# Will this change to a Trainium2 kernel pass its check?

The kernel runs 3 model parts in a row (whispd, granmoe, helium) on the 8 cores of one Trainium2 chip. It is written with Tile and Bass and kept as a source tree under src/, which a build step joins into one file. The check builds it, runs it in the instruction-level simulator with the race detector on, and compares the outputs with a reference. The source before the change passes.

## The change

~~~diff
--- a/src/common/exchange.py
+++ b/src/common/exchange.py
@@ -1,27 +1,33 @@
+from contextlib import contextmanager
 from concourse import bass, mybir
 from concourse.replica_groups import get_hbm_peer
 from src.common.dt import GROUP
-def broadcast(k, dst, src, stream=None, **pattern):
-    with k.tc.collective(replica_groups=GROUP, shared_outs=[dst], sems=1, stream=stream) as cc:
-        inc = cc.remote_dma_broadcast_einops(dst, src, remote_sem=cc.sems[0], **pattern)
-        cc.wait_inc(cc.sems[0], inc, acquire=[dst])
-def all_gather(k, dst, src, pattern, stream=None):
-    broadcast(k, dst, src, stream, repeat=pattern)
-def all_to_all(k, dst, src, pattern, stream=None):
-    broadcast(k, dst, src, stream, rearrange=pattern)
-def to_pair(k, stream, sends):
-    dsts = [dst for dst, _, _ in sends]
-    with k.tc.collective(replica_groups=GROUP, shared_outs=dsts, sems=1, stream=stream) as cc:
-        sem = cc.sems[0]
-        for arm in k.tc.SwitchCoreId([mybir.EngineType.Pool], n=128):
+class Exchange:
+    def __init__(self, cc, dsts):
+        self.cc, self.dsts = cc, dsts
+    def broadcast(self, src, hold=False, **pattern):
+        [dst] = self.dsts
+        inc = self.cc.remote_dma_broadcast_einops(dst, src, remote_sem=self.cc.sems[0], **pattern)
+        self.cc.wait_inc(self.cc.sems[0], inc, acquire=[dst], block_collective=hold)
+    def gather(self, src, pattern, hold=False):
+        self.broadcast(src, hold, repeat=pattern)
+    def scatter(self, src, pattern, hold=False):
+        self.broadcast(src, hold, rearrange=pattern)
+    def to_pair(self, tc, srcs, engines):
+        sem = self.cc.sems[0]
+        for arm in tc.SwitchCoreId([mybir.EngineType.Pool], n=128):
             peer = get_hbm_peer(arm.pa)
-            cc.remote_dma_fused([
+            self.cc.remote_dma_fused([
                 bass.RemoteDMATransfer(
-                    dma_engine_mask=engines & peer.peer_dma_mask,
+                    dma_engine_mask=mask & peer.peer_dma_mask,
                     srcs=[src],
                     dsts=[bass.Dst(dst, rid=peer.peer_routing_id, pnc=peer.peer_pid, write_sem=sem.sem)],
                 )
-                for dst, src, engines in sends
+                for dst, src, mask in zip(self.dsts, srcs, engines, strict=True)
             ])
-        cc.wait_inc(sem, sum(e.bit_count() for _, _, e in sends), acquire=dsts)
+        self.cc.wait_inc(sem, sum(e.bit_count() for e in engines), acquire=self.dsts)
+@contextmanager
+def opened(k, *dsts, stream=None):
+    with k.tc.collective(replica_groups=GROUP, shared_outs=list(dsts), sems=1, stream=stream) as cc:
+        yield Exchange(cc, list(dsts))
 
--- a/src/common/stream.py
+++ b/src/common/stream.py
@@ -5,10 +5,6 @@
     buf: str
     src: object
     part: object = slice(None)
-def pieces(buf, src, width=256):
-    for at in range(0, src.shape[2], width):
-        cols = slice(at, at + width)
-        yield Load(buf, src[:, :, cols], (slice(None), slice(None), cols))
 class Gate(NamedTuple):
     mark: str
 class Stream:
--- a/src/common/transpose.py
+++ b/src/common/transpose.py
@@ -1,5 +1,5 @@
-def blocks(k, out, x, which, rows):
-    x = x[:rows, :].rearrange("t (p c) -> t c p", p=128)
+def blocks(k, out, x, which, rows, major="p"):
+    x = x[:rows, :].rearrange("t (p c) -> t c p" if major == "p" else "t (c p) -> t c p", p=128)
     for i, c in enumerate(which):
         k.nc.tensor.transpose(out[:, i, :rows], x[:, c, :], k["ident"][:rows, :rows])
 
--- a/src/granmoe/loads.py
+++ b/src/granmoe/loads.py
@@ -1,4 +1,4 @@
-from src.common.stream import Gate, Load, pieces
+from src.common.stream import Gate, Load
 def loads(k, parts):
     names = {"g": "gate", "u": "up", "d": "down"}
     for part in parts.split():
@@ -6,7 +6,7 @@
             yield Gate(part[1:-1])
             continue
         src = k.ins[f"granmoe_w_{names[part[0]]}"][int(part[1]), :, :].rearrange("(k p) f -> p k f", p=128)
-        yield from pieces("w" + part, src)
+        yield Load("w" + part, src)
 def gates(k):
     yield Load("gates", k.ins["granmoe_gates"][:, :])
 
--- a/src/granmoe/plan.py
+++ b/src/granmoe/plan.py
@@ -16,7 +16,7 @@
     *[Buf(f"ehT{i}", (128, FT, T), BF16, "g_exp", "g_exp") for i in range(2)],
     Buf("yb", (T, D), BF16, "g_exp", "g_mix"),
     Buf("y5", (128, DT, 24), BF16, "g_mix", "g_mix"),
-    Buf("rx5", (128, 8, DT * 24), BF16, "g_exp", "h_in"),
+    Buf("rx5", (128, 8, DT * 24), BF16, "w_sum", "h_in"),
     Buf("rx6", (128, D), BF16, "g_exp", "h_mix"),
     Buf("sel16", (T, ROWS), BF16, "w_in", "g_mix"),
     Buf("sum16", (128, ROWS), BF16, "w_in", "h_mix"),
--- a/src/granmoe/result.py
+++ b/src/granmoe/result.py
@@ -1,15 +1,10 @@
 from src.common.dt import ALU, F32
-from src.common.exchange import all_gather, all_to_all
 from src.granmoe.config import DT, MIX, ROWS
-def hand_over(k, tokens, bank):
-    n = 24
-    ps = k.banks.tile(bank, (128, DT, n), F32, "y5_ps")
+def tokens(k, which, bank):
+    ps = k.banks.tile(bank, (128, DT, 24), F32, "y5_ps")
     for c in range(DT):
-        k.nc.tensor.matmul(ps[:, c, :], k["yb"][:, c * 128:(c + 1) * 128], k["ident"][:, tokens], start=True, stop=True)
+        k.nc.tensor.matmul(ps[:, c, :], k["yb"][:, c * 128:(c + 1) * 128], k["ident"][:, which], start=True, stop=True)
     k.nc.vector.tensor_copy(k["y5"][:], ps[:])
-    all_gather(k, k["rx5"][:], k["y5"][:].rearrange("p c t -> p (c t)"), "R p n -> S p R n")
-def scatter(k):
-    all_to_all(k, k["rx6"][:], k["yb"][:], "R (S t) d -> S (R t) d", "side")
 def rows(k, bank):
     for n in range(2):
         cols = slice(n * 512, (n + 1) * 512)
@@ -18,7 +13,6 @@
         for lo, hi in ((0, 512),) if n == 0 else ((512, 768), (768, 1024)):
             x = k["x16"][:, lo % 768:lo % 768 + hi - lo]
             k.nc.vector.scalar_tensor_tensor(k["y16"][:, lo:hi], ps[:, lo - 512 * n:hi - 512 * n], MIX, x, ALU.mult, ALU.add)
-def gather(k):
-    all_gather(k, k["rx7"][:], k["y16"][:], "R t d -> S (R t) d", "side")
+def store(k):
     k.nc.sync.dma_start(out=k.outs[1][:, :], in_=k["rx7"][:])
 
--- a/src/helium/out.py
+++ b/src/helium/out.py
@@ -1,6 +1,5 @@
 from concourse import bass
 from src.common.dt import ALU, F32
-from src.common.exchange import all_gather
 from src.common.gemm import chain
 from src.helium.config import B, D, DT, E, G, OUT
 def run(k):
@@ -11,6 +10,6 @@
     first = k.ids.dve % 4 * OUT
     x = k["hxn"][:].rearrange("b c f -> b (c f)")[:, bass.ds(first, OUT)]
     nc.vector.tensor_tensor(k["hy"][:], y[:], x, ALU.add)
-    all_gather(k, k["rx9"][:], k["hy"][:], "R b c -> S b R c")
-    nc.sync.dma_start(out=k.outs[2][:, :], in_=k["rx9"][:].rearrange("b r c -> b (r c)"))
+def store(k):
+    k.nc.sync.dma_start(out=k.outs[2][:, :], in_=k["rx9"][:].rearrange("b r c -> b (r c)"))
 
--- a/src/schedule.py
+++ b/src/schedule.py
@@ -2,7 +2,8 @@
 from src.common import consts, ids, norms, stream, vectors, warm
 from src.common.background import Background
 from src.common.dt import ACT
-from src.common.exchange import all_gather
+from src.common.exchange import opened
+from src.common.stream import Gate
 from src.granmoe import config as gconfig, enter as genter, experts, loads as gloads, plan as gplan, result as gresult, select
 from src.helium import attn, config as hconfig, enter as henter, loads as hloads, out, past, plan as hplan, qkv as hqkv, rope
 from src.whispd import config as wconfig, cross_attn, enter, ffn, loads as wloads, masks, memory, out_proj, plan, qkv, result, self_attn
@@ -16,15 +17,20 @@
     return [*small, *plan.BUFS, *gplan.BUFS, *hplan.BUFS]
 def loads(k):
     yield from wloads.loads(k)
+    yield Gate("mix1")
     yield from hloads.past(k)
-    yield from hloads.weights(k, "kv")
+    yield Gate("keys")
     yield from wloads.second(k)
+    yield Gate("mix2")
     for group in hconfig.VECTORS:
         yield from vectors.loads(k, group)
     yield from gloads.gates(k)
     yield from hloads.trig(k)
-    yield from gloads.loads(k, "g0 u0 d0 g1 u1 d1 g2 u2 d2 g3 u3 d3")
-    yield from hloads.weights(k, "qo")
+    yield from gloads.loads(k, "g0 u0 d0")
+    yield from hloads.weights(k, "k")
+    yield Gate("low")
+    yield from gloads.loads(k, "g1 u1 d1 g2 u2 d2 g3 u3 d3")
+    yield from hloads.weights(k, "vqo")
 def setup(k):
     k.ids = ids.Ids(k.nc)
     k.vec = vectors.Vectors(k, GROUPS)
@@ -33,90 +39,112 @@
     k.nc.scalar.preload_act_table_set(norms.TABLES)
     consts.make(k)
     ids.load(k)
-    warm.run(k, 16, 7)
     k.vec.widen(wconfig.VECTORS[0])
 def late_setup(k):
     g = k.nc.gpsimd
     masks.run(k)
     qkv.set_ones(k, k["v1"])
     g.memset(k["pT1"][:, :, 96:], 0.0)
-    memory.twice(k)
     qkv.set_ones(k, k["cv0"])
     for m in ("mix1", "mix2"):
         g.memset(k[m][64:128, 1, :], 0.0)
+    memory.twice(k)
     enter.residual(k)
+def self_attention(k, bg):
+    with opened(k, k["rx1"][:]) as x:
+        late_setup(k)
+        k.stage("w_qkv")
+        qkv.run(k)
+        k.stage("w_self")
+        self_attn.run(k, bg)
+        k.stage("w_mix1")
+        x.gather(k["mix1"][:], "R p a t -> S p R a t")
+    with opened(k, *memory.key_parts(k, 1), stream="keys") as x:
+        bg.step(7)
+        x.to_pair(k.tc, memory.key_parts(k, 0), memory.ENGINES)
+    k.vec.widen(wconfig.VECTORS[2], 6)
+    k.nc.gpsimd.memset(k["pT2"][:, :, 96:], 0.0)
+def cross_attention(k, bg):
+    with opened(k, *memory.value_parts(k, 1), stream="values") as x:
+        def fill():
+            bg.drain()
+            x.to_pair(k.tc, memory.value_parts(k, 0), memory.ENGINES)
+        k.stage("w_out1")
+        out_proj.run(k, "mix1", "rx1", "woA", "woB", "xb1", "x_1", "h2", "h2T", "whispd_g_c", "whispd_b_c", fill)
+    with opened(k, k["rx2"][:]) as x:
+        k.stage("w_cq")
+        cross_attn.queries(k)
+        select.run(k)
+        k.stage("w_cross")
+        cross_attn.run(k)
+        k.stage("w_mix2")
+        x.gather(k["mix2"][:], "R p a t -> S p R a t")
+    past.zeros(k)
+    past.run(k, (4, 5), (0, 1))
+    warm.run(k, 6, 6)
+def feed_forward(k):
+    with opened(k, k["rx3"][:]) as x:
+        k.stage("w_out2")
+        out_proj.run(k, "mix2", "rx2", "wcoA", "wcoB", "xb2", "x_2", "h3", "h3T", "whispd_g_m", "whispd_b_m", lambda: past.run(k, (6,), (2,)))
+        k.nc.scalar.preload_act_table(ACT.Gelu_apprx_tanh)
+        k.stage("w_up")
+        ffn.up(k)
+        k.nc.scalar.preload_act_table_set(norms.TABLES)
+        k.stage("w_down")
+        ffn.down(k)
+        k.stage("w_sum")
+        x.gather(k["part"][:LOW, :], "R p d -> S p R d", hold=True)
+    with opened(k, k["rx3b"][:], stream="side") as x:
+        x.gather(k["part"][LOW:, :], "R p d -> S p R d")
+    k.vec.widen(hconfig.VECTORS[0], 2)
+    rope.make(k, 3)
+    warm.run(k, 12, 0)
 def whispd(k):
     bg = Background(memory.units(k))
     enter.run(k)
     k.vec.widen(wconfig.VECTORS[1], 4)
-    late_setup(k)
-    k.stage("w_qkv")
-    qkv.run(k)
-    k.stage("w_self")
-    self_attn.run(k, bg)
-    k.stage("w_mix1")
-    all_gather(k, k["rx1"][:], k["mix1"][:], "R p a t -> S p R a t")
-    bg.step(7)
-    memory.send_keys(k)
-    k.vec.widen(wconfig.VECTORS[2])
-    k.nc.gpsimd.memset(k["pT2"][:, :, 96:], 0.0)
-    select.run(k)
-    k.stage("w_out1")
-    def fill():
-        bg.drain()
-        memory.send_values(k)
-    out_proj.run(k, "mix1", "rx1", "woA", "woB", "xb1", "x_1", "h2", "h2T", "whispd_g_c", "whispd_b_c", fill)
-    k.stage("w_cq")
-    cross_attn.queries(k)
-    k.stage("w_cross")
-    cross_attn.run(k)
-    k.stage("w_mix2")
-    all_gather(k, k["rx2"][:], k["mix2"][:], "R p a t -> S p R a t")
-    past.zeros(k)
-    past.run(k, (4, 5), (0, 1))
-    k.stage("w_out2")
-    out_proj.run(k, "mix2", "rx2", "wcoA", "wcoB", "xb2", "x_2", "h3", "h3T", "whispd_g_m", "whispd_b_m", lambda: past.run(k, (6,), (2,)))
-    k.nc.scalar.preload_act_table(ACT.Gelu_apprx_tanh)
-    k.stage("w_up")
-    ffn.up(k)
-    k.nc.scalar.preload_act_table_set(norms.TABLES)
-    k.stage("w_down")
-    ffn.down(k)
-    k.stage("w_sum")
-    all_gather(k, k["rx3"][:], k["part"][:LOW, :], "R p d -> S p R d")
-    all_gather(k, k["rx3b"][:], k["part"][LOW:, :], "R p d -> S p R d", "side")
-    k.vec.widen(hconfig.VECTORS[0], 2)
-    rope.make(k, 3)
-    warm.run(k, 6, 0)
+    self_attention(k, bg)
+    cross_attention(k, bg)
+    feed_forward(k)
 def granmoe(k):
-    k.stage("g_in")
-    genter.run(k, (6, 7))
-    k.stage("g_exp")
-    experts.run(k, lambda: genter.token_norms(k, 4))
-    k.stage("g_mix")
-    gresult.hand_over(k, hconfig.ROWS, 0)
+    with opened(k, k["rx5"][:]) as x:
+        k.stage("g_in")
+        genter.run(k, (6, 7))
+        k.stage("g_exp")
+        experts.run(k, lambda: genter.token_norms(k, 4))
+        k.stage("g_mix")
+        gresult.tokens(k, hconfig.ROWS, 0)
+        x.gather(k["y5"][:].rearrange("p c t -> p (c t)"), "R p n -> S p R n", hold=True)
+    with opened(k, k["rx6"][:], stream="side") as x:
+        x.scatter(k["yb"][:], "R (S t) d -> S (R t) d")
     k.nc.scalar.preload_act_table_set(norms.TABLES)
     result.high(k, 1)
     result.rows(k, 2)
     genter.own_rows(k, 3)
-    gresult.scatter(k)
 def helium(k):
-    k.stage("h_in")
-    henter.run(k)
-    henter.token_norms(k)
-    k.stage("h_qkv")
-    hqkv.run(k)
-    gresult.rows(k, 6)
-    gresult.gather(k)
-    k.stage("h_attn")
-    attn.run(k)
-    k.stage("h_mix")
-    all_gather(k, k["rx8"][:], k["hmix"][:], "R p n -> S p R n")
+    with opened(k, k["rx7"][:], stream="side") as x:
+        k.stage("h_in")
+        henter.run(k)
+        henter.token_norms(k)
+        k.stage("h_qkv")
+        hqkv.run(k)
+        gresult.rows(k, 6)
+        x.gather(k["y16"][:], "R t d -> S (R t) d")
+    with opened(k, k["rx8"][:]) as x:
+        k.stage("h_attn")
+        attn.run(k)
+        k.stage("h_mix")
+        x.gather(k["hmix"][:], "R p n -> S p R n")
+    gresult.store(k)
     henter.natural(k)
-    k.stage("h_out")
-    out.run(k)
+    warm.run(k, 8, 1)
+    with opened(k, k["rx9"][:]) as x:
+        k.stage("h_out")
+        out.run(k)
+        x.gather(k["hy"][:], "R b c -> S b R c")
+    out.store(k)
 def run(k):
-    with k.tc.manual_schedule(engines={EngineType.PE, EngineType.Activation, EngineType.DVE}):
+    with k.tc.manual_schedule(engines={EngineType.PE, EngineType.Activation, EngineType.DVE, EngineType.Pool}):
         setup(k)
         whispd(k)
         granmoe(k)
--- a/src/whispd/config.py
+++ b/src/whispd/config.py
@@ -18,6 +18,6 @@
 VECTORS = [
     Group("vec_in", tuple(Vec(f"whispd_{n}", D) for n in ("g_a", "b_a"))),
     Group("vec_qk", tuple(Vec(f"whispd_b_{n}", COLS, "r") for n in ("q", "k", "ck", "cq"))),
-    Group("vec_w", tuple(Vec(f"whispd_{n}", D) for n in ("g_c", "b_c", "g_m", "b_m", "b_up"))),
+    Group("vec_w", tuple(Vec(f"whispd_{n}", D, "c") for n in ("g_c", "b_c", "g_m", "b_m", "b_up"))),
 ]
 
--- a/src/whispd/cross_attn.py
+++ b/src/whispd/cross_attn.py
@@ -22,7 +22,9 @@
         k = self.k
         s = k.banks.tile(2 * (self.scored % 2), (HALF, 2, 512), F32, "s2_ps")
         for n in range(2):
-            k.nc.tensor.matmul(s[:, n, :384], head(k, "cqA", "cqB", h), keys(k, h, j, n * 384, 384), start=True, stop=True)
+            mm = k.nc.tensor.matmul(s[:, n, :384], head(k, "cqA", "cqB", h), keys(k, h, j, n * 384, 384), start=True, stop=True)
+            if j:
+                k.marks.setdefault("keys", mm)
         k.nc.vector.reduce_max(self.part[:, self.scored:self.scored + 1], s[:, :, :384], axis=XY)
         self.scored += 1
         if j:
--- a/src/whispd/enter.py
+++ b/src/whispd/enter.py
@@ -3,12 +3,12 @@
 from src.common.consts import eps
 from src.common.dt import ACT, ALU, BF16, F32
 from src.whispd.config import HALF, LN_EPS
-def turn(k, h, hT, gain, bias, banks, rows):
+def turn(k, h, hT, gain, bias, banks, rows, major="p"):
     for j in range(2):
         which = range(3 * j, 3 * j + 3)
         t = k.banks.tile(banks[j], (128, 3, rows * len(h)), BF16, "hT_ps")
         for n, one in enumerate(h):
-            transpose.blocks(k, t[:, :, n * rows:(n + 1) * rows], one, which, rows)
+            transpose.blocks(k, t[:, :, n * rows:(n + 1) * rows], one, which, rows, major)
         for i, c in enumerate(which):
             g, b = k.vec.col(gain, c), k.vec.col(bias, c)
             if j:
--- a/src/whispd/ffn.py
+++ b/src/whispd/ffn.py
@@ -5,7 +5,7 @@
     nc = k.nc
     for m in range(KT):
         ps = k.banks.tile(m, (128, HALF), F32, "up_ps")
-        chain(k, ps[:], ((k["wup"][:, c, m::KT], k["h3T"][:, c, :]) for c in range(KT)))
+        chain(k, ps[:], ((k["wup"][:, c, m * 128:(m + 1) * 128], k["h3T"][:, c, :]) for c in range(KT)))
         nc.scalar.activation(k["hidT"][:, m, :], ps[:], ACT.Gelu_apprx_tanh, bias=k.vec.col("whispd_b_up", m))
     nc.gpsimd.tensor_tensor(k["xb3"][:], k["x_2"][:], k["bdown_row"][:], ALU.add)
     nc.gpsimd.tensor_scalar(k["xb3"][:], k["xb3"][:], 0.25, None, ALU.mult)
--- a/src/whispd/loads.py
+++ b/src/whispd/loads.py
@@ -1,5 +1,5 @@
 from src.common import vectors
-from src.common.stream import Load, pieces
+from src.common.stream import Load
 from src.whispd.config import COLS, HALF, KT, LOW, VECTORS
 def wide(w):
     return w[:, :].rearrange("(p c) n -> p c n", c=KT)
@@ -31,12 +31,12 @@
     for part, src in zip("AB", heads(w["o"])):
         yield Load(f"wo{part}", src)
     yield from vectors.loads(k, later)
-    yield Load("wcq", wide(w["cq"]))
+    yield Load("wcq", rows(w["cq"]))
 def second(k):
     yield row(k, "co", HALF)
     for part, src in zip("AB", heads(k.ins["whispd_w_co"])):
-        yield from pieces(f"wco{part}", src)
+        yield Load(f"wco{part}", src)
     yield row(k, "down", HALF)
-    yield from pieces("wup", wide(k.ins["whispd_w_up"]))
-    yield from pieces("wdown", wide(k.ins["whispd_w_down"]))
+    for n in ("up", "down"):
+        yield Load(f"w{n}", rows(k.ins[f"whispd_w_{n}"]))
 
--- a/src/whispd/memory.py
+++ b/src/whispd/memory.py
@@ -1,6 +1,5 @@
 from src.common import transpose
 from src.common.dt import ACT, BF16, F32
-from src.common.exchange import to_pair
 from src.common.gemm import chain
 from src.whispd.config import COLS, E, KT
 from src.whispd.qkv import make_values
@@ -44,9 +43,9 @@
         values(k, i, RING[ring % 4])
         ring += 1
         yield
-def send_keys(k):
-    to_pair(k, "keys", [(k[f"ck{n}1"][:], k[f"ck{n}0"][:], e) for n, e in (("A", 0x00FF), ("B", 0xFF00))])
-def send_values(k):
-    parts = ((slice(0, 3), 0x00FF), (slice(3, 6), 0xFF00))
-    to_pair(k, "values", [(k["cv1"][:, s, :, :], k["cv0"][:, s, :, :], e) for s, e in parts])
+ENGINES = (0x00FF, 0xFF00)
+def key_parts(k, j):
+    return [k[f"ck{n}{j}"][:] for n in "AB"]
+def value_parts(k, j):
+    return [k[f"cv{j}"][:, s, :, :] for s in (slice(0, 3), slice(3, 6))]
 
--- a/src/whispd/out_proj.py
+++ b/src/whispd/out_proj.py
@@ -22,5 +22,5 @@
         norms.row_stats(k, k[x][:, cols], 1, stats, n)
     fill()
     norms.center(k, k[h][:], k[x][:], stats[:], mv[:], rstd[:], eps(k, LN_EPS, HALF))
-    turn(k, [k[h]], k[hT], gain, bias, (2, 3), HALF)
+    turn(k, [k[h]], k[hT], gain, bias, (2, 3), HALF, "c")
 
~~~

## Review

The diff adds Gate("keys"), Gate("mix1"), Gate("mix2") and Gate("low") to loads in src/schedule.py and removes pieces from src/common/stream.py. How is a Gate turned into a wait, on which queue do the loads run, and what happens if the mark does not exist yet?

~~~text
$ cat -n src/common/stream.py | sed -n '1,70p'
1	from typing import NamedTuple
2	from src.common import order
3	RING = 24
4	class Load(NamedTuple):
5	    buf: str
6	    src: object
7	    part: object = slice(None)
8	def pieces(buf, src, width=256):
9	    for at in range(0, src.shape[2], width):
10	        cols = slice(at, at + width)
11	        yield Load(buf, src[:, :, cols], (slice(None), slice(None), cols))
12	class Gate(NamedTuple):
13	    mark: str
14	class Stream:
15	    def __init__(self, k, loads):
16	        self.k, self.loads, self.next, self.count = k, list(loads), 0, 0
17	        self.held = None
18	        self.sems = [k.tc.alloc_semaphore(f"load{i}") for i in range(RING)]
19	    def advance(self):
20	        k = self.k
21	        while self.next < len(self.loads):
22	            one = self.loads[self.next]
23	            if isinstance(one, Gate):
24	                if one.mark not in k.marks:
25	                    return
26	                self.held = k.marks[one.mark]
27	                self.next += 1
28	                continue
29	            if not k.arena.open(one.buf):
30	                return
31	            first = self.next
32	            while self.next < len(self.loads) and getattr(self.loads[self.next], "buf", None) == one.buf:
33	                self.next += 1
34	            self.issue(self.loads[first:self.next])
35	    def issue(self, parts):
36	        k, sem = self.k, self.sems[self.count % RING]
37	        self.count += 1
38	        tile = k[parts[0].buf]
39	        with k.tc.tile_critical(name=f"load_{parts[0].buf}", done={(sem, 16 * len(parts)): [tile[:]]}) as section:
40	            for one in parts:
41	                k.nc.sync.dma_start(out=tile[one.part], in_=one.src).then_inc(sem, 16)
42	        if self.held is not None:
43	            order.after(k, section, self.held, "loads wait for the exchange")
44	            self.held = None
~~~

A Gate stops the stream until its mark is in k.marks, and the next section on the sync queue is ordered after the held instruction; the ring holds 24 semaphores (stream.py lines 3, 18, 23-27, 42-44). Which lines set k.marks, call advance or define stages, and does any line set mix1, mix2, keys and low?

~~~text
$ grep -rnE 'marks|advance\(|\.held|def stage|Gate\(|order\.after|LOW\b|k\.stage|\"mix[12]\"|\"low\"' src
src/schedule.py:9:from src.whispd.config import LOW
src/schedule.py:32:    k.stage("w_in")
src/schedule.py:45:    for m in ("mix1", "mix2"):
src/schedule.py:53:    k.stage("w_qkv")
src/schedule.py:55:    k.stage("w_self")
src/schedule.py:57:    k.stage("w_mix1")
src/schedule.py:58:    all_gather(k, k["rx1"][:], k["mix1"][:], "R p a t -> S p R a t")
src/schedule.py:64:    k.stage("w_out1")
src/schedule.py:68:    out_proj.run(k, "mix1", "rx1", "woA", "woB", "xb1", "x_1", "h2", "h2T", "whispd_g_c", "whispd_b_c", fill)
src/schedule.py:69:    k.stage("w_cq")
src/schedule.py:71:    k.stage("w_cross")
src/schedule.py:73:    k.stage("w_mix2")
src/schedule.py:74:    all_gather(k, k["rx2"][:], k["mix2"][:], "R p a t -> S p R a t")
src/schedule.py:77:    k.stage("w_out2")
src/schedule.py:78:    out_proj.run(k, "mix2", "rx2", "wcoA", "wcoB", "xb2", "x_2", "h3", "h3T", "whispd_g_m", "whispd_b_m", lambda: past.run(k, (6,), (2,)))
src/schedule.py:80:    k.stage("w_up")
src/schedule.py:83:    k.stage("w_down")
src/schedule.py:85:    k.stage("w_sum")
src/schedule.py:86:    all_gather(k, k["rx3"][:], k["part"][:LOW, :], "R p d -> S p R d")
src/schedule.py:87:    all_gather(k, k["rx3b"][:], k["part"][LOW:, :], "R p d -> S p R d", "side")
src/schedule.py:92:    k.stage("g_in")
src/schedule.py:94:    k.stage("g_exp")
src/schedule.py:96:    k.stage("g_mix")
src/schedule.py:104:    k.stage("h_in")
src/schedule.py:107:    k.stage("h_qkv")
src/schedule.py:111:    k.stage("h_attn")
src/schedule.py:113:    k.stage("h_mix")
src/schedule.py:116:    k.stage("h_out")
src/common/ctx.py:8:        self.marks = {}
src/common/ctx.py:11:    def stage(self, name):
src/common/ctx.py:13:        self.stream.advance()
src/common/stream.py:12:class Gate(NamedTuple):
src/common/stream.py:17:        self.held = None
src/common/stream.py:19:    def advance(self):
src/common/stream.py:24:                if one.mark not in k.marks:
src/common/stream.py:26:                self.held = k.marks[one.mark]
src/common/stream.py:42:        if self.held is not None:
src/common/stream.py:43:            order.after(k, section, self.held, "loads wait for the exchange")
src/common/stream.py:44:            self.held = None
src/common/vectors.py:22:    def staged(self):
(61 lines in all)
~~~

The printed lines cover 40 of 61, and show k.marks created at ctx.py line 8 and stage advancing the stream at ctx.py line 13; the setters of mix1, mix2 and low were not among them. Which lines set marks, and which use wcq, wup, wdown, h2T and h3T?

~~~text
$ grep -rnE 'marks\b|wcq|wup|wdown|h2T|h3T|hidT|vec\.col|def (wide|rows|heads)|manual_schedule' src
src/schedule.py:68:    out_proj.run(k, "mix1", "rx1", "woA", "woB", "xb1", "x_1", "h2", "h2T", "whispd_g_c", "whispd_b_c", fill)
src/schedule.py:78:    out_proj.run(k, "mix2", "rx2", "wcoA", "wcoB", "xb2", "x_2", "h3", "h3T", "whispd_g_m", "whispd_b_m", lambda: past.run(k, (6,), (2,)))
src/schedule.py:119:    with k.tc.manual_schedule(engines={EngineType.PE, EngineType.Activation, EngineType.DVE}):
src/common/ctx.py:8:        self.marks = {}
src/common/stream.py:24:                if one.mark not in k.marks:
src/common/stream.py:26:                self.held = k.marks[one.mark]
src/common/vectors.py:49:    def widen(self, group, bank=None):
src/whispd/cross_attn.py:11:        project(k, ps[:], k["wcq"], cols, k["h2T"], slice(0, HALF))
src/whispd/cross_attn.py:12:        k.nc.vector.tensor_scalar(k[name][:], ps[:], k.vec.col("whispd_b_cq", j, rows), None, ALU.add)
src/whispd/result.py:13:def rows(k, bank):
src/whispd/plan.py:27:    Buf("h2T", (128, KT, HALF), BF16, "w_out1", "w_cq"),
src/whispd/plan.py:28:    *[Buf(n, (128, KT, COLS), BF16, "w_in", {"wcq": "w_cq", "wck": "w_out1", "wcv": "w_cross"}[n]) for n in ("wcq", "wck", "wcv")],
src/whispd/plan.py:48:    Buf("h3T", (128, KT, HALF), BF16, "w_out2", "w_up"),
src/whispd/plan.py:50:    Buf("wup", (128, KT, D), BF16, "w_in", "w_up"),
src/whispd/plan.py:51:    Buf("wdown", (128, KT, D), BF16, "w_in", "w_down"),
src/whispd/plan.py:52:    Buf("hidT", (128, KT, HALF), BF16, "w_up", "w_down"),
src/whispd/enter.py:13:            g, b = k.vec.col(gain, c), k.vec.col(bias, c)
src/whispd/memory.py:19:        k.nc.scalar.activation(k["ckA0"][:, cols], ps[:], ACT.Identity, bias=k.vec.col("whispd_b_ck"))
src/whispd/memory.py:26:    k.nc.gpsimd.tensor_copy(k["bck2"][0:64, :], k.vec.col("whispd_b_ck", 1, 64))
src/whispd/memory.py:27:    k.nc.gpsimd.tensor_copy(k["bck2"][64:128, :], k.vec.col("whispd_b_ck", 1, 64))
src/whispd/ffn.py:8:        chain(k, ps[:], ((k["wup"][:, c, m::KT], k["h3T"][:, c, :]) for c in range(KT)))
src/whispd/ffn.py:9:        nc.scalar.activation(k["hidT"][:, m, :], ps[:], ACT.Gelu_apprx_tanh, bias=k.vec.col("whispd_b_up", m))
src/whispd/ffn.py:16:        chain(k, ps[:], ((k["hidT"][:, m, :], k["wdown"][:, m, cols]) for m in range(KT)))
src/whispd/out_proj.py:20:        k.marks.setdefault(mark, first)
src/whispd/loads.py:4:def wide(w):
src/whispd/loads.py:6:def rows(w):
src/whispd/loads.py:10:def heads(w):
src/whispd/loads.py:34:    yield Load("wcq", wide(w["cq"]))
src/whispd/loads.py:40:    yield from pieces("wup", wide(k.ins["whispd_w_up"]))
src/whispd/loads.py:41:    yield from pieces("wdown", wide(k.ins["whispd_w_down"]))
src/whispd/qkv.py:23:        nc.vector.tensor_scalar(k["q" + part][:], ps[:, :HALF], k.vec.col("whispd_b_q", i, rows), None, ALU.add)
src/whispd/qkv.py:24:        nc.vector.tensor_scalar(k["k" + part][:], ps[:, HALF:], k.vec.col("whispd_b_k", i, rows), None, ALU.add)
src/granmoe/experts.py:16:    t = k.banks.tile(4 + i, (128, FT, T), BF16, "hidT_ps")
src/granmoe/result.py:13:def rows(k, bank):
src/granmoe/enter.py:14:                k.marks.setdefault("low", sums(k, ps[:, i, h, :], k["rx3"], 3 * j + i, h, LOW))
src/granmoe/enter.py:21:    g = k.vec.cols("granmoe_g_m", tiles.start, tiles.stop)
src/helium/enter.py:16:        gain = k.vec.cols("helium_g_a", h * UNIQUE, (h + 1) * UNIQUE).rearrange("p (c o) -> p c o", o=1).to_broadcast([128, UNIQUE, B])
~~~

Marks are set at src/whispd/out_proj.py line 20 and src/granmoe/enter.py line 14 ("low"); the hunk on cross_attn.py adds "keys". Hazards so far: the new row layout of wcq, wup, wdown, and gates that wait in a circle. How do rows, wide and heads lay out a weight, and which loads precede each gate?

~~~text
$ cat -n src/whispd/loads.py | sed -n '1,45p'
1	from src.common import vectors
2	from src.common.stream import Load, pieces
3	from src.whispd.config import COLS, HALF, KT, LOW, VECTORS
4	def wide(w):
5	    return w[:, :].rearrange("(p c) n -> p c n", c=KT)
6	def rows(w):
7	    return w[:, :].rearrange("(k p) n -> p k n", p=128)
8	def row(k, name, parts=128):
9	    return Load(f"b{name}_row", k.ins[f"whispd_b_{name}"][:].partition_broadcast(parts))
10	def heads(w):
11	    w = w[:, :].rearrange("(g j) n -> j g n", j=COLS)
12	    return w[:128], w[128:]
13	def loads(k):
14	    w = {n: k.ins[f"whispd_w_{n}"] for n in ("q", "k", "v", "o", "cq", "ck", "cv")}
15	    x, mem = k.ins["whispd_x"], rows(k.ins["whispd_mem"])
16	    inward, qk, later = VECTORS
17	    yield Load("x2", x[:2 * LOW, :].rearrange("(i t) d -> t i d", i=2), slice(0, LOW))
18	    yield Load("x2", x[2 * LOW:, :].rearrange("(i t) d -> t i d", i=2), slice(LOW, HALF))
19	    yield from vectors.loads(k, inward)
20	    for n in "qk":
21	        yield Load(f"w{n}", wide(w[n]))
22	    yield from vectors.loads(k, qk)
23	    yield Load("wv", wide(w["v"]))
24	    yield row(k, "v", 1)
25	    for i in range(2):
26	        yield Load(f"mem{i}", mem[:, 3 * i:3 * i + 3, :])
27	    yield Load("wck", wide(w["ck"]))
28	    yield row(k, "o", HALF)
29	    yield Load("wcv", wide(w["cv"]))
30	    yield row(k, "cv", 1)
31	    for part, src in zip("AB", heads(w["o"])):
32	        yield Load(f"wo{part}", src)
33	    yield from vectors.loads(k, later)
34	    yield Load("wcq", wide(w["cq"]))
35	def second(k):
36	    yield row(k, "co", HALF)
37	    for part, src in zip("AB", heads(k.ins["whispd_w_co"])):
38	        yield from pieces(f"wco{part}", src)
39	    yield row(k, "down", HALF)
40	    yield from pieces("wup", wide(k.ins["whispd_w_up"]))
41	    yield from pieces("wdown", wide(k.ins["whispd_w_down"]))
~~~

From the hunk on src/whispd/cross_attn.py: where does the marked matmul run, and does wcq contract over the same order as h2T?

~~~text
$ cat -n src/whispd/cross_attn.py | sed -n '1,60p'
1	from src.common import softmax
2	from src.common.dt import ALU, F32, XY
3	from src.whispd.config import COLS, HALF, SCALE
4	from src.whispd.mix import divide, turn
5	from src.whispd.qkv import V, project
6	from src.whispd.self_attn import head
7	def queries(k):
8	    k.nc.gpsimd.tensor_tensor(k["xb2"][:], k["x_1"][:], k["bco_row"][:], ALU.add)
9	    for j, (name, cols, rows) in enumerate((("cqA", slice(0, 128), 128), ("cqB", slice(128, COLS), 64))):
10	        ps = k.banks.tile(j, (rows, HALF), F32, "cq_ps")
11	        project(k, ps[:], k["wcq"], cols, k["h2T"], slice(0, HALF))
12	        k.nc.vector.tensor_scalar(k[name][:], ps[:], k.vec.col("whispd_b_cq", j, rows), None, ALU.add)
13	def keys(k, h, j, at, n):
14	    return (k[f"ckB{j}"][0:64, :] if h == 2 else k[f"ckA{j}"][64 * h:64 * h + 64, :])[:, at:at + n]
15	class Heads:
16	    def __init__(self, k):
17	        self.k, self.scored = k, 0
18	        self.part = k.small.tile([HALF, 6], F32, name="max2_part")
19	        self.mx = k.small.tile([HALF, 3], F32, name="max2")
20	        self.pv = k.banks.tile(7, (128, 3, V), F32, "pv2_ps")
21	    def scores(self, h, j):
22	        k = self.k
23	        s = k.banks.tile(2 * (self.scored % 2), (HALF, 2, 512), F32, "s2_ps")
24	        for n in range(2):
25	            k.nc.tensor.matmul(s[:, n, :384], head(k, "cqA", "cqB", h), keys(k, h, j, n * 384, 384), start=True, stop=True)
26	        k.nc.vector.reduce_max(self.part[:, self.scored:self.scored + 1], s[:, :, :384], axis=XY)
27	        self.scored += 1
28	        if j:
29	            softmax.row_max(k, self.mx[:, h:h + 1], self.part[:, 2 * h:2 * h + 2])
30	            softmax.neg_diag(k, k["diag2"][:, h, :], self.mx[:, h:h + 1], HALF)
31	    def weights(self, h, n):
32	        k = self.k
33	        st = k.banks.tile(4 + n, (128, 4, HALF), F32, "st2_ps")
34	        softmax.shift(k, st[:], k["diag2"][:, h:h + 1, :].to_broadcast([HALF, 4, HALF]), 128, start=True)
35	        for i in range(4):
36	            j, t = divmod(4 * n + i, 6)
37	            k.nc.tensor.matmul(st[:, i, :], keys(k, h, j, t * 128, 128), head(k, "cqA", "cqB", h), start=False, stop=i == 3)
38	        softmax.exp(k, k["pT2"][:, 12 * h + 4 * n:12 * h + 4 * n + 4, :HALF], st[:], SCALE)
39	    def mix(self, h, n):
40	        k = self.k
41	        for i in range(4 * n, 4 * n + 4):
42	            k.nc.tensor.matmul(self.pv[:, h, :], k["pT2"][:, 12 * h + i, :], k[f"cv{i // 6}"][:, i % 6, h, :], start=i == 0, stop=i == 11)
43	        if n == 2:
44	            divide(k, k["mixn2"], self.pv[:, h, :], h)
45	ORDER = "s00 s01 s10 w00 w01 w02 s11 m00 m01 m02 s20 w10 w11 w12 s21 m10 m11 m12 w20 w21 w22 m20 m21 m22"
46	def run(k):
47	    heads = Heads(k)
48	    steps = {"s": heads.scores, "w": heads.weights, "m": heads.mix}
49	    for step in ORDER.split():
50	        steps[step[0]](int(step[1]), int(step[2]))
51	    turn(k, k["mix2"], k["mixn2"], (0, 2))
~~~

rows in loads.py lines 6-7 matches the c-major h2T, h3T and hidT products, subject to the vector layout. New hazard: cross_attn.py line 8 reads bco_row, whose load (loads.py line 36) now stands behind the keys gate, set only in the later scores. What does k[...] in ctx.py line 8's class do with a buffer that no load has opened?

~~~text
$ cat -n src/common/ctx.py | sed -n '1,40p'
1	from src.common.arena import Arena
2	from src.common.banks import Banks
3	class Ctx:
4	    def __init__(self, tc, ins, outs, sbuf, psum, bufs, stages):
5	        self.tc, self.nc, self.ins, self.outs = tc, tc.nc, ins, outs
6	        self.arena = Arena(sbuf, bufs, stages)
7	        self.banks = Banks(psum)
8	        self.marks = {}
9	    def __getitem__(self, name):
10	        return self.arena[name]
11	    def stage(self, name):
12	        self.arena.now = self.arena.at[name]
13	        self.stream.advance()
~~~

From k.arena.open at stream.py line 29: where is the arena defined, and what first and last stages do bco_row and the rx buffers in the diff have?

~~~text
$ grep -rnE 'class Arena|class Buf|def open|def close|bco_row|_row\"|\"rx[0-9b]+\"|row\(k, |f\"b\{|STAGES' src
src/main.py:7:        k = Ctx(tc, ins, outs, sbuf, psum, schedule.bufs(), schedule.STAGES)
src/schedule.py:10:STAGES = ["w_in", "w_qkv", "w_self", "w_mix1", "w_out1", "w_cq", "w_cross", "w_mix2", "w_out2", "w_up", "w_down", "w_sum",
src/schedule.py:58:    all_gather(k, k["rx1"][:], k["mix1"][:], "R p a t -> S p R a t")
src/schedule.py:68:    out_proj.run(k, "mix1", "rx1", "woA", "woB", "xb1", "x_1", "h2", "h2T", "whispd_g_c", "whispd_b_c", fill)
src/schedule.py:74:    all_gather(k, k["rx2"][:], k["mix2"][:], "R p a t -> S p R a t")
src/schedule.py:78:    out_proj.run(k, "mix2", "rx2", "wcoA", "wcoB", "xb2", "x_2", "h3", "h3T", "whispd_g_m", "whispd_b_m", lambda: past.run(k, (6,), (2,)))
src/schedule.py:86:    all_gather(k, k["rx3"][:], k["part"][:LOW, :], "R p d -> S p R d")
src/schedule.py:87:    all_gather(k, k["rx3b"][:], k["part"][LOW:, :], "R p d -> S p R d", "side")
src/schedule.py:114:    all_gather(k, k["rx8"][:], k["hmix"][:], "R p n -> S p R n")
src/common/arena.py:5:class Buf(NamedTuple):
src/common/arena.py:30:class Arena:
src/common/arena.py:36:    def open(self, name):
src/whispd/cross_attn.py:8:    k.nc.gpsimd.tensor_tensor(k["xb2"][:], k["x_1"][:], k["bco_row"][:], ALU.add)
src/whispd/masks.py:8:    row = k.small.tile([HALF, 2, HALF], F32, name="token_row")
src/whispd/result.py:11:            sums(k, ps[:, c, h, :], k["rx3b"], c, h, 32)
src/whispd/plan.py:9:    Buf("bv_row", (1, COLS), BF16, "w_in", "w_qkv"),
src/whispd/plan.py:20:    Buf("rx1", (128, 8, 2, HALF), BF16, "w_in", "w_out1"),
src/whispd/plan.py:23:    *[Buf(n, (HALF, D), BF16, "w_in", "w_up") for n in ("bo_row", "bco_row", "bdown_row")],
src/whispd/plan.py:29:    Buf("bcv_row", (1, COLS), BF16, "w_in", "w_cross"),
src/whispd/plan.py:42:    Buf("rx2", (128, 8, 2, HALF), BF16, "w_in", "w_out2"),
src/whispd/plan.py:57:    Buf("rx3", (LOW, 8, D), BF16, "w_mix2", "g_in"),
src/whispd/plan.py:58:    Buf("rx3b", (HALF - LOW, 8, D), BF16, "w_mix2", "g_mix"),
src/whispd/enter.py:32:    k.nc.gpsimd.tensor_tensor(k["xb1"][:], own, k["bo_row"][:], ALU.add)
src/whispd/memory.py:30:    make_values(k, ps[:], [k["memT"][:, c, i * 128:(i + 1) * 128] for c in range(KT)], k["wcv"], k["bcv_row"])
src/whispd/ffn.py:10:    nc.gpsimd.tensor_tensor(k["xb3"][:], k["x_2"][:], k["bdown_row"][:], ALU.add)
src/whispd/loads.py:8:def row(k, name, parts=128):
src/whispd/loads.py:9:    return Load(f"b{name}_row", k.ins[f"whispd_b_{name}"][:].partition_broadcast(parts))
src/whispd/loads.py:24:    yield row(k, "v", 1)
src/whispd/loads.py:28:    yield row(k, "o", HALF)
src/whispd/loads.py:30:    yield row(k, "cv", 1)
src/whispd/loads.py:36:    yield row(k, "co", HALF)
src/whispd/loads.py:39:    yield row(k, "down", HALF)
src/whispd/qkv.py:27:        make_values(k, v[:, i, :], [hT[:, c, i * HALF:(i + 1) * HALF] for c in range(KT)], k["wv"], k["bv_row"])
src/granmoe/result.py:10:    all_gather(k, k["rx5"][:], k["y5"][:].rearrange("p c t -> p (c t)"), "R p n -> S p R n")
src/granmoe/result.py:12:    all_to_all(k, k["rx6"][:], k["yb"][:], "R (S t) d -> S (R t) d", "side")
src/granmoe/result.py:17:        k.nc.tensor.matmul(ps[:], k["sum16"][:], k["rx6"][:, cols], start=True, stop=True)
src/granmoe/result.py:22:    all_gather(k, k["rx7"][:], k["y16"][:], "R t d -> S (R t) d", "side")
src/granmoe/result.py:23:    k.nc.sync.dma_start(out=k.outs[1][:, :], in_=k["rx7"][:])
src/granmoe/plan.py:19:    Buf("rx5", (128, 8, DT * 24), BF16, "g_exp", "h_in"),
src/granmoe/plan.py:20:    Buf("rx6", (128, D), BF16, "g_exp", "h_mix"),
(48 lines in all)
~~~

Arena indexing decides it: ctx.py line 10 delegates k[...] to the arena, and plan.py line 23 gives bco_row the stages w_in to w_up, while its gate opens only after the cross scores. Does arena.py raise, open the buffer on first use, or hand out the tile without a load, when bco_row is indexed at w_cq?

~~~text
$ cat -n src/common/arena.py | sed -n '1,75p'
1	from typing import NamedTuple
2	from src.common.dt import nbytes
3	LIMIT = 200 * 1024
4	STEP = 64
5	class Buf(NamedTuple):
6	    name: str
7	    shape: tuple
8	    dtype: object
9	    first: str
10	    last: str
11	def lay_out(bufs, stages):
12	    at = {s: i for i, s in enumerate(stages)}
13	    span = {b.name: (at[b.first], at[b.last], -(-nbytes(b.shape, b.dtype) // STEP) * STEP) for b in bufs}
14	    assert len(span) == len(bufs), "two buffers of one name"
15	    placed, offsets = [], {}
16	    for b in sorted(bufs, key=lambda b: (span[b.name][0] - span[b.name][1], -span[b.name][2])):
17	        first, last, size = span[b.name]
18	        assert first <= last, b
19	        busy = sorted((o, o + n) for o, n, f, l in placed if f <= last and first <= l)
20	        o = 0
21	        for lo, hi in busy:
22	            if o + size <= lo:
23	                break
24	            o = max(o, hi)
25	        placed.append((o, size, first, last))
26	        offsets[b.name] = o
27	    top = max(o + n for o, n, _, _ in placed)
28	    assert top <= LIMIT, f"SBUF plan takes {top} of {LIMIT} bytes"
29	    return offsets, top
30	class Arena:
31	    def __init__(self, pool, bufs, stages):
32	        self.pool, self.bufs, self.tiles = pool, {b.name: b for b in bufs}, {}
33	        self.at = {s: i for i, s in enumerate(stages)}
34	        self.now = 0
35	        self.offsets, self.top = lay_out(bufs, stages)
36	    def open(self, name):
37	        return self.at[self.bufs[name].first] <= self.now
38	    def __getitem__(self, name):
39	        b = self.bufs[name]
40	        assert self.at[b.first] <= self.now <= self.at[b.last], f"{name} is used outside its stages ({b.first} to {b.last})"
41	        if name not in self.tiles:
42	            self.tiles[name] = self.pool.tile(list(b.shape), b.dtype, name=name, offset=self.offsets[name])
43	        return self.tiles[name]
~~~

Arena lines 38-43 hand out the tile at w_cq without a load, so the bco_row read is emitted ahead of its only load. Tile may refuse this, or the simulator may catch it. Which lines in lib/concourse speak of reads of unwritten or uninitialized memory, or of a tile without a writer?

~~~text
$ grep -rnE '[Uu]ninit|unwritten|never written|not been written|without a writer|no writer|before (it is |any |being )?writ|read.before.write|undefined read' lib/concourse
(library or docs, not printed)
~~~

Stage bounds come next: opened(...) in the diff indexes buffers at earlier stages and arena.py line 40 asserts the bounds. What first stages do rx7, rx8, rx9 and the ck and cv buffers have, and is bco_row loaded anywhere else?

~~~text
$ grep -rnE 'Buf\(\"(rx[789]|hy|hmix|sel16|sum16|part|pT2|xb2|x_1|vec|cv|ck|y16)|Buf\(f\"|Buf\(n,|Buf\(g|\(\"co\"|k, \"co\"|yield Load' src
src/common/stream.py:11:        yield Load(buf, src[:, :, cols], (slice(None), slice(None), cols))
src/common/vectors.py:28:        yield Buf(g.name + "_b", g.staged, BF16, first, last)
src/common/vectors.py:29:        yield Buf(g.name, (P, g.columns), F32, first, last)
src/common/vectors.py:35:            yield Load(group.name + "_b", src[:].rearrange("(p c) -> p c", p=P), (slice(None), slice(at, at + v.tiles)))
src/common/vectors.py:37:            yield Load(group.name + "_b", src[:].rearrange("(r c) -> r c", c=P), slice(at, at + v.tiles))
src/common/vectors.py:39:            yield Load(group.name + "_b", src[:].rearrange("(r c) -> r c", r=1), slice(i, i + 1))
src/whispd/plan.py:8:    *[Buf(n, (128, KT, COLS), BF16, "w_in", "w_qkv") for n in ("wq", "wk", "wv")],
src/whispd/plan.py:15:    *[Buf(n, (HALF, 2, HALF), BF16, "w_in", "w_self") for n in ("mask", "maskT")],
src/whispd/plan.py:23:    *[Buf(n, (HALF, D), BF16, "w_in", "w_up") for n in ("bo_row", "bco_row", "bdown_row")],
src/whispd/plan.py:25:    Buf("x_1", (HALF, D), F32, "w_out1", "w_cq"),
src/whispd/plan.py:28:    *[Buf(n, (128, KT, COLS), BF16, "w_in", {"wcq": "w_cq", "wck": "w_out1", "wcv": "w_cross"}[n]) for n in ("wcq", "wck", "wcv")],
src/whispd/plan.py:30:    *[Buf(f"mem{i}", (128, 3, D), BF16, "w_in", "w_mix1") for i in range(2)],
src/whispd/plan.py:34:    *[Buf(f"{n}{i}", (128, S // 2), BF16, "w_in", "w_cross") for n in ("ckA", "ckB") for i in range(2)],
src/whispd/plan.py:35:    *[Buf(f"cv{i}", (128, 6, HEADS, E + 1), BF16, "w_in", "w_cross") for i in range(2)],
src/whispd/plan.py:39:    Buf("pT2", (128, 36, 128), BF16, "w_mix1", "w_cross"),
src/whispd/plan.py:45:    Buf("xb2", (HALF, D), F32, "w_cq", "w_out2"),
src/whispd/plan.py:53:    Buf("part", (HALF, D), BF16, "w_in", "w_sum"),
src/whispd/loads.py:17:    yield Load("x2", x[:2 * LOW, :].rearrange("(i t) d -> t i d", i=2), slice(0, LOW))
src/whispd/loads.py:18:    yield Load("x2", x[2 * LOW:, :].rearrange("(i t) d -> t i d", i=2), slice(LOW, HALF))
src/whispd/loads.py:21:        yield Load(f"w{n}", wide(w[n]))
src/whispd/loads.py:23:    yield Load("wv", wide(w["v"]))
src/whispd/loads.py:26:        yield Load(f"mem{i}", mem[:, 3 * i:3 * i + 3, :])
src/whispd/loads.py:27:    yield Load("wck", wide(w["ck"]))
src/whispd/loads.py:29:    yield Load("wcv", wide(w["cv"]))
src/whispd/loads.py:32:        yield Load(f"wo{part}", src)
src/whispd/loads.py:34:    yield Load("wcq", wide(w["cq"]))
src/whispd/loads.py:36:    yield row(k, "co", HALF)
src/granmoe/plan.py:6:    *[Buf(f"wg{e}", (128, DT, F), BF16, FROM[e], "g_exp") for e in range(4)],
src/granmoe/plan.py:7:    *[Buf(f"wu{e}", (128, DT, F), BF16, FROM[e], "g_exp") for e in range(4)],
src/granmoe/plan.py:8:    *[Buf(f"wd{e}", (128, FT, D), BF16, FROM[e], "g_exp") for e in range(4)],
src/granmoe/plan.py:15:    *[Buf(f"{n}{i}", (T, F), BF16, "g_exp", "g_exp") for n in ("sg", "hid") for i in range(2)],
src/granmoe/plan.py:16:    *[Buf(f"ehT{i}", (128, FT, T), BF16, "g_exp", "g_exp") for i in range(2)],
src/granmoe/plan.py:21:    Buf("sel16", (T, ROWS), BF16, "w_in", "g_mix"),
src/granmoe/plan.py:22:    Buf("sum16", (128, ROWS), BF16, "w_in", "h_mix"),
src/granmoe/plan.py:24:    Buf("y16", (ROWS, D), BF16, "g_mix", "h_mix"),
src/granmoe/plan.py:25:    Buf("rx7", (T, D), BF16, "g_exp", "end"),
src/granmoe/loads.py:11:    yield Load("gates", k.ins["granmoe_gates"][:, :])
src/helium/plan.py:35:    Buf("hmix", (E, N), BF16, "h_attn", "h_mix"),
src/helium/plan.py:36:    Buf("rx8", (E, 8, N), BF16, "g_exp", "h_out"),
src/helium/plan.py:37:    Buf("hy", (B, OUT), BF16, "h_out", "end"),
(44 lines in all)
~~~

The lib grep pointed to bass_interp_rust.pyi lines 453-465: reads of unwritten bytes raise by default. The plan grep shows cv, ck, rx7 and rx8 bounds that fit the diff's earlier opens; rx9 was not shown. Remaining: does Tile's build itself refuse or hang on a tile read before its first write?

~~~text
$ grep -rnE '(read|reads|reader|consum|use)[a-z]* .{0,60}(before|without|no|has no) .{0,40}(writ|producer|alloc).*(raise|error|deadlock|refus|[Ww]arn)|(raise|assert|Error).{0,80}(read|use)[a-z]* .{0,50}(written|writer|write|producer)|class .*(Deadlock|Uninit|Unwritten)' lib/concourse
(library or docs, not printed)
~~~

The Tile grep named only DeadlockInfo, DeadlockException and DeadlockContext in bass_interp.py, so no build refusal of an unwritten read was shown, though its pattern was narrow. Still open: rx9's bounds, the meaning of the vector order "c", and which mark name out_proj.py line 20 receives.

~~~text
$ grep -rnE '\"rx9\"|\brx9\b|mark[ ,=)]|== \"[prc]\"|def (run|widen|staged|col|cols)\(.*(mix|self)|class (Vec|Group)|staged|assert|order: str|tensor\.transpose' src
src/common/transpose.py:4:        k.nc.tensor.transpose(out[:, i, :rows], x[:, c, :], k["ident"][:rows, :rows])
src/common/arena.py:14:    assert len(span) == len(bufs), "two buffers of one name"
src/common/arena.py:18:        assert first <= last, b
src/common/arena.py:28:    assert top <= LIMIT, f"SBUF plan takes {top} of {LIMIT} bytes"
src/common/arena.py:40:        assert self.at[b.first] <= self.now <= self.at[b.last], f"{name} is used outside its stages ({b.first} to {b.last})"
src/common/banks.py:7:        assert bank * BANK + nbytes(shape, dtype) <= 8 * BANK, name
src/common/stream.py:24:                if one.mark not in k.marks:
src/common/vectors.py:5:class Vec(NamedTuple):
src/common/vectors.py:12:class Group(NamedTuple):
src/common/vectors.py:22:    def staged(self):
src/common/vectors.py:23:        if self.major == "p":
src/common/vectors.py:25:        return (self.columns, P) if self.major == "c" else (len(self.vecs), self.vecs[0].size)
src/common/vectors.py:28:        yield Buf(g.name + "_b", g.staged, BF16, first, last)
src/common/vectors.py:34:        if v.major == "p":
src/common/vectors.py:36:        elif v.major == "c":
src/common/vectors.py:41:class Vectors:
src/common/vectors.py:47:                self.at[v.name] = (g.name, i, len(g.vecs)) if g.major == "r" else (g.name, at, 1)
src/common/vectors.py:49:    def widen(self, group, bank=None):
src/common/vectors.py:51:        if group.major == "p":
src/common/vectors.py:59:            nc.tensor.transpose(t[:w, c * n:(c + 1) * n], b[:, c * P:c * P + w], ident)
src/common/vectors.py:61:    def col(self, name, i=0, rows=P):
src/common/vectors.py:64:    def cols(self, name, lo, hi):
src/common/vectors.py:66:        assert step == 1
src/whispd/mix.py:11:        k.nc.tensor.transpose(t[:], x[:, lo:hi], ident)
src/whispd/result.py:17:            k.nc.tensor.transpose(t[:, c, :], x[:, c, :], k["ident"][:])
src/whispd/out_proj.py:8:def run(k, mark, rx, wA, wB, residual, x, h, hT, gain, bias, fill):
src/whispd/out_proj.py:20:        k.marks.setdefault(mark, first)
src/granmoe/experts.py:18:        nc.tensor.transpose(t[:, f, :], k[f"hid{i}"][:, f * 128:(f + 1) * 128], k["ident"][:])
src/build.py:87:            assert isinstance(n.ctx, ast.Load) and n.lineno == n.end_lineno, f"{at}: not supported"
src/helium/past.py:10:            nc.tensor.transpose(t[:, i, :], k["kpast"][:, 8 * j + i, :], k["ident"][:])
src/helium/plan.py:38:    Buf("rx9", (B, 8, OUT), BF16, "g_exp", "end"),
src/helium/enter.py:37:        k.nc.tensor.transpose(t[:, c, :], k["hx"][:, c, :], k["ident"][:])
src/helium/out.py:14:    all_gather(k, k["rx9"][:], k["hy"][:], "R b c -> S b R c")
src/helium/out.py:15:    nc.sync.dma_start(out=k.outs[2][:, :], in_=k["rx9"][:].rearrange("b r c -> b (r c)"))
~~~

The lines show rx9 lives from g_exp to end, vectors.py lines 25 and 36 support order c, and out_proj.py line 8 receives mark from its caller. Closed: stage bounds of rx1, rx2, rx3, rx7, rx8 and rx9, and the c-major weights. Open: the arena's total with the longer rx5, and Pool order around collectives. What does the check report for bco_row, read before its load?

## Verdict

1. The change puts Gate("keys") before wloads.second, whose first load is bco_row (loads.py line 36), printed as its one load.
2. Before, no gate stood between the first loads and second(), so that load could be issued before cross_attn.queries.
3. Now stream.py lines 23-25 return until "keys" is in k.marks. The diff sets it in scores with j=1, inside cross_attn.run. queries comes earlier, at w_cq, and its line 8 reads bco_row on Pool to make xb2. ctx.py line 13 advances the stream only at a stage, so the load is issued at w_mix2, after that read.
4. No assert stops it: plan.py line 23 gives bco_row w_in to w_up, and arena.py lines 40-43 create the tile on indexing. lay_out (line 19) gives it bytes to itself from w_in on, so Pool reads unwritten bytes. bass_interp_rust.pyi lines 453-465 say that such a read raises by default.
5. Layouts close: h2T and h3T become c-major, matching rows (loads.py lines 6-7) for wcq and wup; hidT with index m*128+p matches wdown, and vectors.py line 36 supports "c".
6. Stage bounds of rx1, rx2, rx3, rx7, rx8 and rx9 fit the earlier opens.
7. Open: the SBUF total with the longer rx5, Pool order around collectives, and whether Tile's build refuses an unwritten read. They weigh less; a bad read is likely.

Forecast: bad read.

## The check

~~~text
tile_stack_whispd_granmoe_helium.py: 47 modules, 1286 lines
E   concourse.bass_interp.WorkerFailure: Worker process crashed during simulation: 2 (exit code 1), 4 (exit code 1), 5 (exit code 1), 6 (exit code 1)
E   Worker 2 raised RuntimeError: Attempt to read data for sbuf tensor bco_row_882 (id: 78) accessed memory that's uninitialized [len(self.mem_ids) = 178]
E   caused by RuntimeError: in instruction I-883: OpDebugInfo(OpDebugInfoData { op_name: None, tensorizer_id: None, filename: Some("tile_stack_whispd_granmoe_helium.py"), lineno: Some(825), bass_funcname: Some("whispd_cross_attn__queries"), kernel_name: Some("test_tile_stack_whispd_granmoe_helium:timed_kernel"), 
E   (The other workers' errors are in this exception's `raised`, and on stderr.)
1 failed
~~~

## Finding the cause

The run confirmed the read of unwritten bco_row in queries. Moving its load ahead of the keys gate is the likely cure. From the gates in the schedule.py hunk: which lines read gates, the trig tables or past, and could any of them still stand ahead of its gated load?

~~~text
$ grep -rnE '\"gates\"|k\[\"(kpast|vpast|trig|cos|sin|wco[AB]|bdown_row|bco_row|hw[a-z]*)|select\.|rope\.|past\.|def (past|weights|trig|loads|second)|Gate\(|trig' src
src/schedule.py:18:def loads(k):
src/schedule.py:20:    yield Gate("mix1")
src/schedule.py:22:    yield Gate("keys")
src/schedule.py:24:    yield Gate("mix2")
src/schedule.py:28:    yield from hloads.trig(k)
src/schedule.py:31:    yield Gate("low")
src/schedule.py:77:        select.run(k)
src/schedule.py:82:    past.zeros(k)
src/schedule.py:83:    past.run(k, (4, 5), (0, 1))
src/schedule.py:88:        out_proj.run(k, "mix2", "rx2", "wcoA", "wcoB", "xb2", "x_2", "h3", "h3T", "whispd_g_m", "whispd_b_m", lambda: past.run(k, (6,), (2,)))
src/schedule.py:100:    rope.make(k, 3)
src/common/stream.py:8:class Gate(NamedTuple):
src/common/vectors.py:30:def loads(k, group):
src/whispd/cross_attn.py:8:    k.nc.gpsimd.tensor_tensor(k["xb2"][:], k["x_1"][:], k["bco_row"][:], ALU.add)
src/whispd/cross_attn.py:33:    def weights(self, h, n):
src/whispd/self_attn.py:14:def weights(k, h):
src/whispd/ffn.py:10:    nc.gpsimd.tensor_tensor(k["xb3"][:], k["x_2"][:], k["bdown_row"][:], ALU.add)
src/whispd/loads.py:13:def loads(k):
src/whispd/loads.py:35:def second(k):
src/granmoe/plan.py:9:    Buf("gates", (T, 4), BF16, "w_in", "g_exp"),
src/granmoe/enter.py:29:    k.nc.vector.tensor_scalar(k["weight"][:], k["gates"][:], k["rstd_g"][:], None, ALU.mult)
src/granmoe/loads.py:2:def loads(k, parts):
src/granmoe/loads.py:6:            yield Gate(part[1:-1])
src/granmoe/loads.py:11:    yield Load("gates", k.ins["granmoe_gates"][:, :])
src/helium/past.py:10:            nc.tensor.transpose(t[:, i, :], k["kpast"][:, 8 * j + i, :], k["ident"][:])
src/helium/attn.py:30:        nc.tensor.matmul(mix[:, G * b:G * b + G], k["vpast"][:, b, :], k["hp"][:, G * b:G * b + G], start=False, stop=b == B - 1)
src/helium/rope.py:3:    nc, swap, col = k.nc, k["swap"], k["trig_col"]
src/helium/rope.py:9:    ps = k.banks.tile(bank, (128, 2), F32, "trig_ps")
src/helium/rope.py:10:    twice = k["trig2"][:].rearrange("k (i o) -> k i o", o=2)
src/helium/rope.py:11:    nc.gpsimd.tensor_copy(twice, k["trig"][:].rearrange("k (i o) -> k i o", o=1).to_broadcast([2, 64, 2]))
src/helium/rope.py:12:    nc.tensor.matmul(ps[:], k["trig2"][:], k["ident"][:2, :2], start=True, stop=True)
src/helium/plan.py:12:    Buf("trig", (2, 64), BF16, "w_in", "g_exp"),
src/helium/plan.py:13:    Buf("trig2", (2, 128), BF16, "w_sum", "w_sum"),
src/helium/plan.py:14:    Buf("trig_col", (128, 2), F32, "w_sum", "w_sum"),
src/helium/loads.py:2:def trig(k):
src/helium/loads.py:4:        yield Load("trig", k.ins[f"helium_{n}"][:, :], slice(i, i + 1))
src/helium/loads.py:5:def past(k):
src/helium/loads.py:8:def weights(k, names):
src/helium/qkv.py:11:        chain(k, q[:, g, :], ((k["hwq"][:, c, g * E:(g + 1) * E], pairs[:, c, :, g]) for c in range(DT)))
src/helium/qkv.py:13:    chain(k, kk[:], ((k["hwk"][:, c, :], x[:, c, :]) for c in range(DT)))
(43 lines in all)
~~~

The change edits the load order in src/schedule.py: what does the current text there show of the order of gates and stages around the load of bco_row?

~~~text
$ cat -n src/schedule.py | sed -n '10,85p'
10	from src.whispd.config import LOW
11	STAGES = ["w_in", "w_qkv", "w_self", "w_mix1", "w_out1", "w_cq", "w_cross", "w_mix2", "w_out2", "w_up", "w_down", "w_sum",
12	          "g_in", "g_exp", "g_mix", "h_in", "h_qkv", "h_attn", "h_mix", "h_out", "end"]
13	GROUPS = [*wconfig.VECTORS, *hconfig.VECTORS]
14	SHARDS = {**wconfig.SHARDS, **gconfig.SHARDS, **hconfig.SHARDS}
15	def bufs():
16	    small = [*consts.bufs("w_in", "end"), *ids.bufs("w_in", "end"), *vectors.bufs(GROUPS, "w_in", "h_in")]
17	    return [*small, *plan.BUFS, *gplan.BUFS, *hplan.BUFS]
18	def loads(k):
19	    yield from wloads.loads(k)
20	    yield Gate("mix1")
21	    yield from hloads.past(k)
22	    yield Gate("keys")
23	    yield from wloads.second(k)
24	    yield Gate("mix2")
25	    for group in hconfig.VECTORS:
26	        yield from vectors.loads(k, group)
27	    yield from gloads.gates(k)
28	    yield from hloads.trig(k)
29	    yield from gloads.loads(k, "g0 u0 d0")
30	    yield from hloads.weights(k, "k")
31	    yield Gate("low")
32	    yield from gloads.loads(k, "g1 u1 d1 g2 u2 d2 g3 u3 d3")
33	    yield from hloads.weights(k, "vqo")
34	def setup(k):
35	    k.ids = ids.Ids(k.nc)
36	    k.vec = vectors.Vectors(k, GROUPS)
37	    k.stream = stream.Stream(k, loads(k))
38	    k.stage("w_in")
39	    k.nc.scalar.preload_act_table_set(norms.TABLES)
40	    consts.make(k)
41	    ids.load(k)
42	    k.vec.widen(wconfig.VECTORS[0])
43	def late_setup(k):
44	    g = k.nc.gpsimd
45	    masks.run(k)
46	    qkv.set_ones(k, k["v1"])
47	    g.memset(k["pT1"][:, :, 96:], 0.0)
48	    qkv.set_ones(k, k["cv0"])
49	    for m in ("mix1", "mix2"):
50	        g.memset(k[m][64:128, 1, :], 0.0)
51	    memory.twice(k)
52	    enter.residual(k)
53	def self_attention(k, bg):
54	    with opened(k, k["rx1"][:]) as x:
55	        late_setup(k)
56	        k.stage("w_qkv")
57	        qkv.run(k)
58	        k.stage("w_self")
59	        self_attn.run(k, bg)
60	        k.stage("w_mix1")
61	        x.gather(k["mix1"][:], "R p a t -> S p R a t")
62	    with opened(k, *memory.key_parts(k, 1), stream="keys") as x:
63	        bg.step(7)
64	        x.to_pair(k.tc, memory.key_parts(k, 0), memory.ENGINES)
65	    k.vec.widen(wconfig.VECTORS[2], 6)
66	    k.nc.gpsimd.memset(k["pT2"][:, :, 96:], 0.0)
67	def cross_attention(k, bg):
68	    with opened(k, *memory.value_parts(k, 1), stream="values") as x:
69	        def fill():
70	            bg.drain()
71	            x.to_pair(k.tc, memory.value_parts(k, 0), memory.ENGINES)
72	        k.stage("w_out1")
73	        out_proj.run(k, "mix1", "rx1", "woA", "woB", "xb1", "x_1", "h2", "h2T", "whispd_g_c", "whispd_b_c", fill)
74	    with opened(k, k["rx2"][:]) as x:
75	        k.stage("w_cq")
76	        cross_attn.queries(k)
77	        select.run(k)
78	        k.stage("w_cross")
79	        cross_attn.run(k)
80	        k.stage("w_mix2")
81	        x.gather(k["mix2"][:], "R p a t -> S p R a t")
82	    past.zeros(k)
83	    past.run(k, (4, 5), (0, 1))
84	    warm.run(k, 6, 6)
85	def feed_forward(k):
~~~

The mark that opens mix1 is set at out_proj.py line 20: which instruction is it, and at what point of w_out1 does it stand?

~~~text
$ cat -n src/whispd/out_proj.py | sed -n '1,30p'
1	from concourse import bass
2	from src.common import norms
3	from src.common.consts import eps
4	from src.common.dt import ALU, F32
5	from src.common.gemm import chain
6	from src.whispd.config import D, GROUPS, HALF, LN_EPS
7	from src.whispd.enter import turn
8	def run(k, mark, rx, wA, wB, residual, x, h, hT, gain, bias, fill):
9	    mine = k[rx][:].rearrange("p (g h) a t -> p h g a t", h=2)[:, bass.ds(k.ids.pe % 2, 1), :, :, :]
10	    mine = mine.rearrange("p o g a t -> p (o g) a t")
11	    stats = k.small.tile([HALF, 2, 6], F32, name=f"st_{x}")
12	    mv = k.small.tile([HALF, 2], F32, name=f"mv_{x}")
13	    rstd = k.small.tile([HALF, 1], F32, name=f"rs_{x}")
14	    for n in range(2):
15	        cols = slice(n * 384, (n + 1) * 384)
16	        ps = k.banks.tile(n, (HALF, 384), F32, "o_ps")
17	        pairs = [(mine[:, g, 0, :], k[wA][:, g, cols]) for g in range(GROUPS)]
18	        pairs += [(mine[0:64, g, 1, :], k[wB][:, g, cols]) for g in range(GROUPS)]
19	        first = chain(k, ps[:], pairs)
20	        k.marks.setdefault(mark, first)
21	        k.nc.vector.tensor_tensor(k[x][:, cols], ps[:], k[residual][:, cols], ALU.add)
22	        norms.row_stats(k, k[x][:, cols], 1, stats, n)
23	    fill()
24	    norms.center(k, k[h][:], k[x][:], stats[:], mv[:], rstd[:], eps(k, LN_EPS, HALF))
25	    turn(k, [k[h]], k[hT], gain, bias, (2, 3), HALF, "c")
~~~

A patch would touch src/whispd/loads.py: which lines does the changed file hold for loads and second, so that the load of bco_row can be moved?

~~~text
$ cat -n src/whispd/loads.py | sed -n '13,45p'
13	def loads(k):
14	    w = {n: k.ins[f"whispd_w_{n}"] for n in ("q", "k", "v", "o", "cq", "ck", "cv")}
15	    x, mem = k.ins["whispd_x"], rows(k.ins["whispd_mem"])
16	    inward, qk, later = VECTORS
17	    yield Load("x2", x[:2 * LOW, :].rearrange("(i t) d -> t i d", i=2), slice(0, LOW))
18	    yield Load("x2", x[2 * LOW:, :].rearrange("(i t) d -> t i d", i=2), slice(LOW, HALF))
19	    yield from vectors.loads(k, inward)
20	    for n in "qk":
21	        yield Load(f"w{n}", wide(w[n]))
22	    yield from vectors.loads(k, qk)
23	    yield Load("wv", wide(w["v"]))
24	    yield row(k, "v", 1)
25	    for i in range(2):
26	        yield Load(f"mem{i}", mem[:, 3 * i:3 * i + 3, :])
27	    yield Load("wck", wide(w["ck"]))
28	    yield row(k, "o", HALF)
29	    yield Load("wcv", wide(w["cv"]))
30	    yield row(k, "cv", 1)
31	    for part, src in zip("AB", heads(w["o"])):
32	        yield Load(f"wo{part}", src)
33	    yield from vectors.loads(k, later)
34	    yield Load("wcq", rows(w["cq"]))
35	def second(k):
36	    yield row(k, "co", HALF)
37	    for part, src in zip("AB", heads(k.ins["whispd_w_co"])):
38	        yield Load(f"wco{part}", src)
39	    yield row(k, "down", HALF)
40	    for n in ("up", "down"):
41	        yield Load(f"w{n}", rows(k.ins[f"whispd_w_{n}"]))
~~~

The lines show gates read only after g_in in the printed matches, and out_proj.py line 20 sets the mark, before fill, from what chain returns. In the printed lines only bco_row is read ahead of its gated load; the grep showed 40 of 43 lines. Does the check pass when that load stands ahead of both gates?

The message names bco_row, read uninitialized by whispd_cross_attn__queries. cross_attn.py line 8 reads k["bco_row"] at stage w_cq (schedule.py lines 75-76). Its load is the first of second (loads.py line 36), which schedule.py line 23 now places behind Gate("keys") of line 22. That mark is set by the j=1 scores inside cross_attn.run at schedule.py line 79, after queries, and the stream advances only at a stage, so the load is issued at w_mix2 (line 80), after the read in program order. The change set this off by adding that gate in front of all of second. The other loads of second have their printed readers at w_out2 or later, so bco_row alone moves to the end of the ungated loads.

~~~diff
--- a/src/whispd/loads.py
+++ b/src/whispd/loads.py
@@ -32,8 +32,8 @@
         yield Load(f"wo{part}", src)
     yield from vectors.loads(k, later)
     yield Load("wcq", rows(w["cq"]))
+    yield row(k, "co", HALF)
 def second(k):
-    yield row(k, "co", HALF)
     for part, src in zip("AB", heads(k.ins["whispd_w_co"])):
         yield Load(f"wco{part}", src)
     yield row(k, "down", HALF)
~~~

The load of bco_row is issued before both gates, so queries should wait for written bytes and the uninitialized read should be gone. The kernel likely passes; the run stopped at the earlier fault, so a later hazard behind it cannot be excluded.

~~~text
tile_stack_whispd_granmoe_helium.py: 47 modules, 1286 lines
Relative error of output 0 in the simulator: 4.667e-03
Relative error of output 1 in the simulator: 4.865e-03
Relative error of output 2 in the simulator: 5.770e-03
1 passed
~~~

The fix was run again with one part left out at a time (lines of the changed kernel):
- src/whispd/loads.py:35: needed; without it: E   AssertionError: Releasing unallocated Tile BassTileRelease(name='I-2341', opcode='TileRelease', engine=EngineType.SP, debug=OpDebugInfo(op_name=None, tensorizer_id=None, filename='
- src/whispd/loads.py:36: not needed, the check passes without it.

What is left of the fix, which passes:

~~~diff
--- a/src/whispd/loads.py
+++ b/src/whispd/loads.py
@@ -32,6 +32,7 @@
         yield Load(f"wo{part}", src)
     yield from vectors.loads(k, later)
     yield Load("wcq", rows(w["cq"]))
+    yield row(k, "co", HALF)
 def second(k):
     yield row(k, "co", HALF)
     for part, src in zip("AB", heads(k.ins["whispd_w_co"])):
~~~

## Why

In the changed src/schedule.py, Gate("keys") stands before wloads.second, whose first load fills bco_row. Stream.advance returns at a gate whose mark is missing. The change sets "keys" in the j=1 scores of cross_attn.run, after cross_attn.queries has emitted the gpsimd read of bco_row at stage w_cq, so the load could be issued at w_mix2 at the earliest. The arena's stage assert holds, since bco_row lives from w_in to w_up. The run bore this out: worker 2 raised an uninitialized read of bco_row in whispd_cross_attn__queries. With a load of bco_row added ahead of both gates the check passed, even with the gated load kept.

In these runs the kernel failed where bco_row's only load waited behind a gate whose mark came after its reader, and passed where a load waited behind no such gate.

Read before the verdict: src/common/stream.py:1-70, src/whispd/loads.py:1-45, src/whispd/cross_attn.py:1-60, src/common/ctx.py:1-40, src/common/arena.py:1-75.
